# Will this change to a Trainium2 kernel pass its check?

The kernel runs 3 model parts in a row (ditl, mixerb, mamba370) on the 8 cores of one Trainium2 chip. It is written with Tile and Bass and kept as a source tree under src/, which a build step joins into one file. The check builds it, runs it in the instruction-level simulator with the race detector on, and compares the outputs with a reference. The source before the change passes.

## The change

~~~diff
--- a/src/common/memory_map.py
+++ b/src/common/memory_map.py
@@ -20,8 +20,6 @@
 _put("pick32", [128, 2, 32], F32, "boot", "boot")
 _put("pick", [128, 2, 32], BF16, "boot", "end")
 _put("b_v", [1, 128], BF16, "boot", "qkv")
-_put("rows", [1, 1536], BF16, "boot", "sum1")
-_put("w1", [1, 2, 384], BF16, "attn", "sum1")
 _put("one", [1, 1], F32, "boot", "end")
 _put("one_row", [1, 128], F32, "boot", "end")
 _put("stat_row", [1, 2, 32], F32, "fin", "sum0")
@@ -47,7 +45,7 @@
 _put("sq", [128, 8, 32], BF16, "proj", "end")
 _put("root", [128, 32], F32, "proj", "end")
 _put("stat2", [128, 64], F32, "attn", "attn")
-_put("w_mod_a", [128, 2048], BF16, "boot", "mod", at=16_384)
+_put("w_mod_a", [128, 2048], BF16, "boot", "mod", at=11_776)
 _put("w_mod_b", [128, 4096], BF16, "boot", "mod")
 _put("w_q", [128, 8, 128], BF16, "boot", "qkv")
 _put("w_k", [128, 8, 128], BF16, "boot", "qkv")
@@ -57,6 +55,7 @@
 _put("w_dn", [128, 4, 1024], BF16, "boot", "sum0")
 for _i in range(2):
     _put(f"g_t{_i}", [128, 768], BF16, "boot", "sum1")
+    _put(f"b_t{_i}", [128, 768], BF16, "boot", "sum1")
     _put(f"tu{_i}", [128, 2, 384], BF16, "boot", "sum1")
     _put(f"td{_i}", [128, 3, 256], BF16, "boot", "sum1")
     _put(f"cu{_i}", [128, 6, 384], BF16, "boot", "sum1")
@@ -64,7 +63,7 @@
 _put("w_in", [128, 8, 772], BF16, "boot", "min")
 _put("w_om", [128, 2, 1024], BF16, "boot", "mout")
 for _i in range(4):
-    _x = _put(f"x{_i}", [128, 1024], BF16, "boot", "norm1", at=111_744 if _i == 0 else None)
+    _x = _put(f"x{_i}", [128, 1024], BF16, "boot", "norm1", at=110_208 if _i == 0 else None)
 _put("xh", [128, 4, 1024], BF16, "norm1", "norm1")
 _put("hT", [128, 8, 512], BF16, "norm1", "qkv")
 _put("qT", [128, 512], BF16, "qkv", "attn")
@@ -126,7 +125,7 @@
 _put("y2", [128, 8, 32], BF16, "msum", "end")
 for _n in ("00", "01", "10", "11"):
     _put("y2_rows" + _n, [128, 512], BF16, "end", "end", at=BUFFERS["w_o"][0] if _n == "00" else None)
-_put("mod_all_a", [128, 8, 16], F32, "boot", "end", at=166_400)
+_put("mod_all_a", [128, 8, 16], F32, "boot", "end", at=164_864)
 _put("mod_all_b", [128, 8, 32], F32, "boot", "end")
 for _h in "ba":
     _put("mix_all_" + _h, [128, 8, 32], BF16, "boot", "end")
--- a/src/mamba370/layer.py
+++ b/src/mamba370/layer.py
@@ -6,9 +6,9 @@
     act, dve = prog.act, prog.dve
     with prog.section("mamba") as sec:
         warm.keep(prog, sec, GATE_BANK, 13)
+        u = {GET: proj.u_tile(prog, GET), PUT: proj.u_tile(prog, PUT)}
         m_rst, m_tok = norm.roots(prog, sec)
         m_dt = proj.dt(prog, sec)
-        u = {GET: proj.u_tile(prog, GET), PUT: proj.u_tile(prog, PUT)}
         softplus = decay.exponent(prog, sec, m_dt, m_tok)
         tables.load(prog, "silu")
         ub = {GET: proj.scale_u(prog, GET, u[GET], m_rst), PUT: proj.scale_u(prog, PUT, u[PUT])}
--- a/src/mixerb/config.py
+++ b/src/mixerb/config.py
@@ -5,10 +5,8 @@
 BLOCKS = (0, 1)
 G_C, B_C, B_UP, B_DN, B_TU = (0, 12), (6, 18), (24, 27), (30, 36), (42, 45)
 B_TD = (74, 76)
-B_T = (0, 768)
 MEAN, VAR, RSTD, SHIFT = 12, 13, 14, 16
 ROW_BANKS, STAT_BANK, X1_PAIRS, TURN_BANKS = (6, 7), 5, (3, 0), (2, 3)
-W1_BANK = 2
 ENTER_BANKS = (0, 3)
 WARM_ROWS = 0
 WARM_BANK = 4
--- a/src/mixerb/loads.py
+++ b/src/mixerb/loads.py
@@ -1,5 +1,5 @@
 from src.common.loading import matrix
-from src.mixerb.config import B_T, B_TD
+from src.mixerb.config import B_TD
 def vectors(ins):
     out = []
     for i in (0, 1):
@@ -9,13 +9,9 @@
     return out
 def block(prog, i):
     sb, ins = prog.sb, prog.ins
-    out = [(sb(f"g_t{i}"), [(sb(f"g_t{i}")[:], ins[f"mixerb_g_t{i}"][:].partition_broadcast(128))])]
+    out = [(sb(n), [(sb(n)[:], ins["mixerb_" + n][:].partition_broadcast(128))]) for n in (f"g_t{i}", f"b_t{i}")]
     keys = (("tu", f"w_tu{i}"), ("td", f"w_td{i}"), ("cu", f"w_c{i}up"), ("cd", f"w_c{i}down"))
     return out + [matrix(sb(f"{name}{i}"), ins["mixerb_" + key][:, :]) for name, key in keys]
-def rows(prog):
-    sb, ins = prog.sb, prog.ins
-    parts = [(B_T[i], 768, f"mixerb_b_t{i}") for i in (0, 1)]
-    return [(sb("rows"), [(sb("rows")[0:1, at : at + n], ins[name][:].unsqueeze(0)) for at, n, name in parts])]
 def spec():
     cores = ("core_a", "core_b", "hbm")
     out = {}
--- a/src/mixerb/token_mix.py
+++ b/src/mixerb/token_mix.py
@@ -1,18 +1,19 @@
 from concourse import mybir
 from src.common import tables
-from src.mixerb.config import B_T, B_TU, HALF, W1_BANK, X1_PAIRS
+from src.mixerb.config import B_TU, HALF, X1_PAIRS
 ACTF = mybir.ActivationFunctionType
 def mix(prog, sec, block, every, ready, free, read):
     nc, sb, banks = prog.nc, prog.sb, prog.banks
     pe, act = prog.pe, prog.act
-    h, u, tu, td, line, w1 = sb("ht"), sb("u"), sb(f"tu{block}"), sb(f"td{block}"), sb("rows"), sb("w1")
-    sec.hold(pe, h, tu, td, line, u, w1, every, sb("ident"))
+    h, u, tu, td, bias = sb("ht"), sb("u"), sb(f"tu{block}"), sb(f"td{block}"), sb(f"b_t{block}")
+    sec.hold(pe, h, tu, td, bias, u, every, sb("ident"))
     made = []
     pe.after(free)
     for m in range(3):
-        for n in range(2):
-            b = B_T[block] + n * HALF
-            nc.tensor.matmul(banks.wide(m, HALF)[:, n, :], w1[:, block, m * 128 : (m + 1) * 128], line[0:1, b : b + HALF], start=True, stop=False)
+        for j in range(2):
+            for n in range(2):
+                nc.tensor.matmul(banks.wide(m, HALF)[:, n, :], tu[:, j, m * 128 : (m + 1) * 128], bias[:, n * HALF : (n + 1) * HALF],
+                                 start=j == 0, stop=False)
     pe.after(*read)
     residual(prog, every, 0)
     for m in range(3):
@@ -46,15 +47,4 @@
             for q in range(4):
                 prog.nc.tensor.matmul(out[32 * q : 32 * q + 32, ft * 128 : (ft + 1) * 128], every[:, 4 * j + q, 3 * n + ft, :], prog.sb("ident")[:],
                                       start=ft == 0, stop=False, skip_group_check=True)
-def sums_of_up(prog, block):
-    nc, sb, pe, act, w1 = prog.nc, prog.sb, prog.pe, prog.act, prog.sb("w1")
-    tu, out = sb(f"tu{block}"), prog.banks.f32(W1_BANK)[0:1, 0:384]
-    with prog.section(f"w_tu_sums{block}") as sec:
-        for j in range(2):
-            inst = nc.tensor.matmul(out, sb("ones")[:, 0:1], tu[:, j, :], start=j == 0, stop=j == 1)
-        m = pe.up(inst)
-        sec.free(m, tu, sb("ones"))
-        act.after(m)
-        m = act.up(nc.scalar.copy(w1[:, block, :], out))
-        sec.free(m, w1, prog.banks.pair(W1_BANK // 2))
 
--- a/src/schedule.py
+++ b/src/schedule.py
@@ -9,7 +9,7 @@
 from src.mamba370 import out as mamba_out
 from src.mamba370 import output as mamba_output
 from src.mamba370 import setup as mamba_setup
-from src.mixerb import block, enter, sums, token_mix
+from src.mixerb import block, enter, sums
 from src.mixerb import loads as mixerb_loads
 from src.mixerb import output as mixerb_output
 def run(tc, ins, outs):
@@ -22,14 +22,15 @@
         mod.first(prog)
         prog.exchange.gather("mod_a", prog.sb("mod_mine_a"))
         load_own(prog)
-        load_ditl(prog)
-        ditl(prog)
+        ditl(prog, load_ditl(prog))
         mixer(prog)
         mamba(prog)
 def load_ditl(prog):
     vec = prog.sb("vec_b")
     vectors = vector_rows(vec, mixerb_loads.vectors(prog.ins)) + mamba_loads.vectors(prog, vec)
-    prog.stream.run("loads_ditl", ditl_loads.rest(prog) + mixerb_loads.rows(prog) + [(vec, vectors)])
+    *rest, down = ditl_loads.rest(prog)
+    prog.stream.run("loads_ditl", rest)
+    return [down, (vec, vectors)]
 def load_own(prog):
     vec = prog.sb("vec_b")
     prog.read_rank("pool")
@@ -39,7 +40,7 @@
     prog.read_rank("sp")
     loads = mixerb_loads.block(prog, 1) + mamba_loads.all_of(prog) + mamba_loads.own_values(prog)
     prog.stream.run("loads_later", loads, after=prog.sb("y0_all_b"))
-def ditl(prog):
+def ditl(prog, later):
     sb, exchange = prog.sb, prog.exchange
     consts.columns(prog, "m", 7)
     consts.columns(prog, "a", 7)
@@ -50,6 +51,7 @@
     exchange.gather("mod_b", sb("mod_mine_b"))
     for half in "ba":
         exchange.scatter("mix_" + half, sb("mixT_" + half))
+    prog.stream.run("loads_down", later, after=sb("mix_all_a"))
     mod.add_rest(prog)
     own.biases(prog)
     consts.later(prog)
@@ -66,7 +68,6 @@
     exchange.gather("y0_b", sb("y0_b")[:, 0:6, :])
     enter.stats(prog, 0, sb("y0_b"))
     exchange.gather_rows("stat0", sb("stat_row"))
-    token_mix.sums_of_up(prog, 0)
     exchange.let_pass("y0_all_b")
     exchange.gather("y0_rest", sb("y0_b")[:, 6:8, :])
 def mixer(prog):
@@ -75,7 +76,6 @@
     block.run(prog, 0, sb("y0_all_b"))
     exchange.scatter("partm0", sb("partm0"))
     ffn.down(prog, "a")
-    token_mix.sums_of_up(prog, 1)
     sums.add(prog, 0, sb("x2_own"))
     exchange.gather("x2", sb("x2_own"))
     enter.stats(prog, 1, sb("x2_own"))
~~~

## Review

The change swaps the rows and w1 tiles for b_t0 and b_t1, moves three fixed addresses and splits loads_ditl. How does src/common/memory_map.py place tiles, and which tiles have fixed addresses there?

~~~text
$ cat -n src/common/memory_map.py | sed -n '1,80p'
1	from concourse import mybir
2	from src.common.phases import PHASE
3	F32, BF16 = mybir.dt.float32, mybir.dt.bfloat16
4	SLAB = 212_000
5	BUFFERS = {}
6	_at = {"next": 0}
7	def _put(name, shape, dtype, born, dies, at=None):
8	    size = 4 if dtype == F32 else 2
9	    for d in shape[1:]:
10	        size *= d
11	    off = _at["next"] if at is None else at
12	    BUFFERS[name] = (off, shape, dtype, PHASE[born], PHASE[dies])
13	    _at["next"] = off + size + -size % 32
14	    return _at["next"]
15	_put("ident", [128, 128], BF16, "boot", "end", at=0)
16	_put("zeros", [128, 512], BF16, "boot", "end")
17	_put("steps", [128, 384], BF16, "boot", "end")
18	_put("mask3", [128, 384], BF16, "boot", "end")
19	_put("ones", [128, 128], BF16, "boot", "end")
20	_put("pick32", [128, 2, 32], F32, "boot", "boot")
21	_put("pick", [128, 2, 32], BF16, "boot", "end")
22	_put("b_v", [1, 128], BF16, "boot", "qkv")
23	_put("rows", [1, 1536], BF16, "boot", "sum1")
24	_put("w1", [1, 2, 384], BF16, "attn", "sum1")
25	_put("one", [1, 1], F32, "boot", "end")
26	_put("one_row", [1, 128], F32, "boot", "end")
27	_put("stat_row", [1, 2, 32], F32, "fin", "sum0")
28	_put("rms_row", [1, 1, 32], F32, "sum1", "sum1")
29	_put("ones_row", [1, 512], BF16, "boot", "end")
30	_put("vec_a", [22, 128], BF16, "boot", "attn")
31	_put("vec_m", [48, 128], BF16, "boot", "mod")
32	_put("vec_b", [78, 128], BF16, "boot", "attn")
33	_put("col_a", [128, 22], F32, "boot", "end")
34	_put("col_m", [128, 48], F32, "boot", "qkv")
35	_put("col_b", [128, 78], F32, "boot", "end")
36	_put("eps", [128, 2], F32, "boot", "end")
37	_put("heads", [128, 12], BF16, "boot", "end")
38	_put("skip", [128, 4], F32, "boot", "end")
39	_put("cond_in", [1, 128], BF16, "boot", "mod")
40	_put("cond", [128, 1], BF16, "mod", "mod")
41	_put("mod_mine_a", [128, 16], F32, "mod", "mod")
42	_put("mod_mine_b", [128, 32], F32, "mod", "mod")
43	_put("mod", [128, 48], F32, "norm1", "end")
44	_put("stat1", [128, 4, 16], F32, "norm1", "norm1")
45	_put("gated", [128, 2, 8], F32, "norm1", "end")
46	_put("cen", [128, 8, 32], F32, "proj", "end")
47	_put("sq", [128, 8, 32], BF16, "proj", "end")
48	_put("root", [128, 32], F32, "proj", "end")
49	_put("stat2", [128, 64], F32, "attn", "attn")
50	_put("w_mod_a", [128, 2048], BF16, "boot", "mod", at=16_384)
51	_put("w_mod_b", [128, 4096], BF16, "boot", "mod")
52	_put("w_q", [128, 8, 128], BF16, "boot", "qkv")
53	_put("w_k", [128, 8, 128], BF16, "boot", "qkv")
54	_put("w_v", [128, 8, 128], BF16, "boot", "qkv")
55	_put("w_o", [128, 8, 1024], BF16, "boot", "proj")
56	_put("w_up", [128, 8, 512], BF16, "boot", "ffn")
57	_put("w_dn", [128, 4, 1024], BF16, "boot", "sum0")
58	for _i in range(2):
59	    _put(f"g_t{_i}", [128, 768], BF16, "boot", "sum1")
60	    _put(f"tu{_i}", [128, 2, 384], BF16, "boot", "sum1")
61	    _put(f"td{_i}", [128, 3, 256], BF16, "boot", "sum1")
62	    _put(f"cu{_i}", [128, 6, 384], BF16, "boot", "sum1")
63	    _put(f"cd{_i}", [128, 3, 768], BF16, "boot", "sum1")
64	_put("w_in", [128, 8, 772], BF16, "boot", "min")
65	_put("w_om", [128, 2, 1024], BF16, "boot", "mout")
66	for _i in range(4):
67	    _x = _put(f"x{_i}", [128, 1024], BF16, "boot", "norm1", at=111_744 if _i == 0 else None)
68	_put("xh", [128, 4, 1024], BF16, "norm1", "norm1")
69	_put("hT", [128, 8, 512], BF16, "norm1", "qkv")
70	_put("qT", [128, 512], BF16, "qkv", "attn")
71	_put("kT", [128, 512], BF16, "qkv", "attn")
72	_put("val", [128, 4, 128], BF16, "qkv", "attn")
73	for _i in range(4):
74	    _put(f"prob{_i}", [128, 512], BF16, "attn", "attn")
75	for _i in range(4):
76	    _put(f"probT{_i}", [128, 4, 128], BF16, "attn", "attn")
77	for _i in range(2):
78	    _put(f"mix{_i}", [128, 128], BF16, "attn", "attn")
79	_put("xo", [64, 1024], BF16, "boot", "norm1")
80	_put("xoT", [128, 8, 64], F32, "norm1", "proj")
~~~

The lines place each tile right after the one before, padded to 32 bytes, with fixed addresses for ident, w_mod_a and x0 so far. Which tiles follow on lines 81 to 160, and which of them carry fixed or borrowed addresses?

~~~text
$ cat -n src/common/memory_map.py | sed -n '81,160p'
81	for _h in "ba":
82	    _put("mixT_" + _h, [128, 8, 32], BF16, "attn", "proj")
83	    _put("x1_" + _h, [128, 8, 32], F32, "proj", "sum1")
84	    _put("x1h_" + _h, [128, 8, 32], BF16, "proj", "proj")
85	    _put("h2_" + _h, [128, 8, 32], BF16, "proj", "ffn")
86	    _put("y0_" + _h, [128, 8, 32], BF16, "fin", "min")
87	_put("diag", [128, 18, 128], BF16, "boot", "mixing")
88	_put("ub", [128, 4, 260], BF16, "boot", "min")
89	for _h in "ba":
90	    _put("hid_" + _h, [128, 4, 256], BF16, "ffn", "sum0", at=_x - 8192 if _h == "b" else None)
91	    _put("part_" + _h, [128, 8, 8, 32], BF16, "ffn", "tok1")
92	_put("y0_rows_b", [128, 2, 1024], BF16, "fin", "tok1", at=BUFFERS["hT"][0])
93	_put("y0_rows_a", [128, 2, 1024], BF16, "fin", "end")
94	_put("ht", [128, 2, 768], BF16, "tok0", "tok1", at=BUFFERS["w_mod_a"][0])
95	_put("u", [128, 3, 768], BF16, "tok0", "tok1")
96	_put("x1m", [128, 2, 768], BF16, "tok0", "sum1")
97	_put("xc", [128, 2, 768], BF16, "chan0", "chan1")
98	_put("hidm", [128, 3, 256], BF16, "chan0", "chan1")
99	_put("hc", [128, 6, 256], BF16, "chan0", "chan1", at=BUFFERS["prob0"][0])
100	_put("xn", [128, 768], BF16, "tok0", "tok1")
101	for _i in range(2):
102	    _put(f"partm{_i}", [128, 8, 6, 32], BF16, f"chan{_i}", f"sum{_i}")
103	_put("x2_own", [128, 6, 32], BF16, "sum0", "sum0")
104	_put("y1", [128, 6, 32], BF16, "sum1", "end")
105	_put("y1_rows", [128, 2, 768], BF16, "min", "end", at=BUFFERS["prob0"][0])
106	_put("row_stats", [128, 6], F32, "tok0", "tok1", at=BUFFERS["stat2"][0])
107	_put("stat3", [128, 2, 20], F32, "tok0", "chan1", at=BUFFERS["stat1"][0])
108	_put("uc", [128, 4, 256], BF16, "min", "mixing", at=BUFFERS["w_o"][0])
109	_put("rst", [128, 256], F32, "min", "min")
110	_put("tok", [128, 2], F32, "min", "min")
111	_put("gu", [128, 2, 256], F32, "min", "min")
112	_put("sg", [128, 2, 256], BF16, "min", "mixing")
113	for _n in ("dt_pre", "dt_low", "dt", "a", "neg_run"):
114	    _put(_n, [128, 2, 4], F32, "min", "mixing")
115	_put("a_parts", [128, 2, 2, 4], BF16, "min", "mixing")
116	_put("rate", [128, 4], F32, "min", "mixing")
117	_put("fade", [128, 4, 384], BF16, "min", "mixing")
118	_put("link", [128, 384], BF16, "min", "mixing")
119	_put("lf", [128, 4, 384], BF16, "mixing", "mixing")
120	_put("vdt", [128, 2, 256], BF16, "mixing", "mixing")
121	for _n in ("m2", "m2g", "sqm"):
122	    _put(_n, [128, 2, 256], BF16, "mixing", "mout")
123	_put("partu", [128, 8, 9, 32], BF16, "mout", "msum")
124	_put("rst2", [128, 32], F32, "msum", "msum")
125	_put("tmp2", [128, 8, 32], F32, "msum", "msum")
126	_put("y2", [128, 8, 32], BF16, "msum", "end")
127	for _n in ("00", "01", "10", "11"):
128	    _put("y2_rows" + _n, [128, 512], BF16, "end", "end", at=BUFFERS["w_o"][0] if _n == "00" else None)
129	_put("mod_all_a", [128, 8, 16], F32, "boot", "end", at=166_400)
130	_put("mod_all_b", [128, 8, 32], F32, "boot", "end")
131	for _h in "ba":
132	    _put("mix_all_" + _h, [128, 8, 32], BF16, "boot", "end")
133	    _put("h2_all_" + _h, [128, 8, 8, 32], BF16, "boot", "end")
134	    _put("part_all_" + _h, [128, 8, 8, 32], BF16, "boot", "end")
135	_put("y0_all_a", [128, 8, 8, 32], BF16, "boot", "end")
136	_put("y0_all_b", [128, 8, 6, 32], BF16, "boot", "end")
137	_put("y0_rest_b", [128, 8, 2, 32], BF16, "boot", "end")
138	_put("stat_all", [1, 2, 8, 32], F32, "boot", "end")
139	_put("rms_all", [1, 1, 8, 32], F32, "boot", "end")
140	_put("partm_all", [128, 8, 6, 32], BF16, "boot", "end")
141	_put("x2_all", [128, 8, 6, 32], BF16, "boot", "end")
142	_put("y1_all", [128, 8, 6, 32], BF16, "boot", "end")
143	_put("partu_all", [128, 8, 9, 32], BF16, "boot", "end")
~~~

By these offsets b_t0 and b_t1 push w_om to end at byte 110,144, below x0 at 110,208; ub ends at 163,488, below mod_all_a at 164,864. Open hazards: shared bytes, late vec_b and w_dn in the load queue, PSUM bank order and the u_tile order in mamba. Where in src/schedule.py are vec_b and w_dn consumed?

~~~text
$ cat -n src/schedule.py | sed -n '1,80p'
1	from src.common import consts
2	from src.common.program import Program
3	from src.common.loading import vector_rows
4	from src.ditl import loads as ditl_loads
5	from src.ditl import attention, ffn, finish, mod, norm1, output, own, proj, qkv
6	from src.mamba370 import layer as mamba_layer
7	from src.mamba370 import loads as mamba_loads
8	from src.mamba370 import norm as mamba_norm
9	from src.mamba370 import out as mamba_out
10	from src.mamba370 import output as mamba_output
11	from src.mamba370 import setup as mamba_setup
12	from src.mixerb import block, enter, sums, token_mix
13	from src.mixerb import loads as mixerb_loads
14	from src.mixerb import output as mixerb_output
15	def run(tc, ins, outs):
16	    prog = Program(tc, ins, outs)
17	    with tc.manual_schedule(), prog.exchange.open() as handle:
18	        prog.exchange.attach(handle)
19	        prog.stream.run("loads_vectors", ditl_loads.vectors(prog), "act")
20	        prog.stream.run("loads_first", ditl_loads.first(prog))
21	        consts.first(prog)
22	        mod.first(prog)
23	        prog.exchange.gather("mod_a", prog.sb("mod_mine_a"))
24	        load_own(prog)
25	        load_ditl(prog)
26	        ditl(prog)
27	        mixer(prog)
28	        mamba(prog)
29	def load_ditl(prog):
30	    vec = prog.sb("vec_b")
31	    vectors = vector_rows(vec, mixerb_loads.vectors(prog.ins)) + mamba_loads.vectors(prog, vec)
32	    prog.stream.run("loads_ditl", ditl_loads.rest(prog) + mixerb_loads.rows(prog) + [(vec, vectors)])
33	def load_own(prog):
34	    vec = prog.sb("vec_b")
35	    prog.read_rank("pool")
36	    loads = ditl_loads.sliced(prog, consts.dram(prog.nc)) + [(vec, mamba_loads.own_taps(prog, vec))]
37	    prog.stream.run("loads_own", loads, "pool")
38	def load_later(prog):
39	    prog.read_rank("sp")
40	    loads = mixerb_loads.block(prog, 1) + mamba_loads.all_of(prog) + mamba_loads.own_values(prog)
41	    prog.stream.run("loads_later", loads, after=prog.sb("y0_all_b"))
42	def ditl(prog):
43	    sb, exchange = prog.sb, prog.exchange
44	    consts.columns(prog, "m", 7)
45	    consts.columns(prog, "a", 7)
46	    mod.add_ones(prog)
47	    norm1.normalize(prog)
48	    qkv.project(prog)
49	    attention.attend(prog)
50	    exchange.gather("mod_b", sb("mod_mine_b"))
51	    for half in "ba":
52	        exchange.scatter("mix_" + half, sb("mixT_" + half))
53	    mod.add_rest(prog)
54	    own.biases(prog)
55	    consts.later(prog)
56	    for half in "ba":
57	        proj.project(prog, half)
58	        exchange.gather("h2_" + half, sb("h2_" + half))
59	    consts.columns(prog, "b", 7)
60	    prog.stream.run("loads_block0", mixerb_loads.block(prog, 0), after=sb("h2_all_b"))
61	    ffn.up(prog, "b")
62	    ffn.down(prog, "b")
63	    exchange.scatter("part_b", sb("part_b"))
64	    ffn.up(prog, "a")
65	    finish.finish(prog, "b")
66	    exchange.gather("y0_b", sb("y0_b")[:, 0:6, :])
67	    enter.stats(prog, 0, sb("y0_b"))
68	    exchange.gather_rows("stat0", sb("stat_row"))
69	    token_mix.sums_of_up(prog, 0)
70	    exchange.let_pass("y0_all_b")
71	    exchange.gather("y0_rest", sb("y0_b")[:, 6:8, :])
72	def mixer(prog):
73	    sb, exchange = prog.sb, prog.exchange
74	    load_later(prog)
75	    block.run(prog, 0, sb("y0_all_b"))
76	    exchange.scatter("partm0", sb("partm0"))
77	    ffn.down(prog, "a")
78	    token_mix.sums_of_up(prog, 1)
79	    sums.add(prog, 0, sb("x2_own"))
80	    exchange.gather("x2", sb("x2_own"))
~~~

The layout lines gave the bytes but not the loading code. Which files of src/ define the stream and its run function?

~~~text
$ grep -rnE 'def |^class ' src/common
src/common/partials.py:1:def add_up(prog, out, parts, begun=False):
src/common/warm.py:1:def fill(prog, out, n):
src/common/warm.py:5:def keep(prog, sec, bank, n):
src/common/arena.py:4:def _bytes(shape, dtype):
src/common/arena.py:9:def check_plan():
src/common/arena.py:16:class Arena:
src/common/arena.py:17:    def __init__(self, nc):
src/common/arena.py:26:    def __getitem__(self, name):
src/common/banks.py:4:class Banks:
src/common/banks.py:5:    def __init__(self, nc):
src/common/banks.py:7:    def pair(self, i):
src/common/banks.py:9:    def f32(self, bank):
src/common/banks.py:11:    def b16(self, bank):
src/common/banks.py:13:    def wide(self, i, cols):
src/common/stream.py:2:class Queue:
src/common/stream.py:3:    def __init__(self, tc, name, engine):
src/common/stream.py:8:class Stream:
src/common/stream.py:9:    def __init__(self, prog):
src/common/stream.py:13:    def run(self, name, loads, queue="sp", after=None):
src/common/tables.py:2:def load(prog, name):
src/common/lanes.py:3:class Lane:
src/common/lanes.py:4:    def __init__(self, tc, name, engine):
src/common/lanes.py:7:    def up(self, inst):
src/common/lanes.py:11:    def after(self, *marks):
src/common/lanes.py:15:class Section:
src/common/lanes.py:16:    def __init__(self, prog, name):
src/common/lanes.py:18:    def __enter__(self):
src/common/lanes.py:24:    def free(self, mark, *tensors):
src/common/lanes.py:26:    def hold(self, lane, *tensors):
src/common/lanes.py:28:    def loaded(self, sem, count, *tensors):
src/common/lanes.py:30:    def __exit__(self, kind, value, trace):
src/common/lanes.py:38:def make_lanes(tc):
src/common/mlp.py:4:def up_gelu(prog, sec, w, tiles, hid, bias, banks, ready=None, free=()):
src/common/mlp.py:21:def down_parts(prog, sec, w, hid, part, made, groups, whole=None, free=()):
src/common/memory_map.py:7:def _put(name, shape, dtype, born, dies, at=None):
src/common/consts.py:7:def dram(nc):
src/common/consts.py:9:def first(prog):
src/common/consts.py:26:def later(prog):
src/common/consts.py:37:def columns(prog, name, bank, table=None):
src/common/elementwise.py:1:def along(v, n):
(76 lines in all)
~~~

The schedule shows consts.columns with name b on line 59, likely the reader of vec_b, and ffn.down on lines 62 and 77. The list places run in src/common/stream.py. How does run queue its loads, count its semaphore and treat after?

~~~text
$ cat -n src/common/stream.py | sed -n '1,50p'
1	RING = {"sp": 12, "act": 4, "pool": 4}
2	class Queue:
3	    def __init__(self, tc, name, engine):
4	        self.engine = engine
5	        self.sems = [tc.alloc_semaphore(f"stream_{name}{i}") for i in range(RING[name])]
6	        self.paced = tc.alloc_semaphore(f"paced_{name}")
7	        self.issued, self.landed = 0, [0] * RING[name]
8	class Stream:
9	    def __init__(self, prog):
10	        self.prog = prog
11	        tc, nc = prog.tc, prog.nc
12	        self.queues = {n: Queue(tc, n, e) for n, e in (("sp", nc.sync), ("act", nc.scalar), ("pool", nc.gpsimd))}
13	    def run(self, name, loads, queue="sp", after=None):
14	        q, done = self.queues[queue], {}
15	        start = list(q.landed)
16	        with self.prog.tc.tile_critical(name=name, done=done):
17	            if after is not None:
18	                q.engine.keepalive_nop([q.engine.lower_ap(after[:])]).then_inc(q.paced, 1)
19	                done[(q.paced, 1)] = [after[:]]
20	            for tensor, pieces in loads:
21	                i = q.issued % len(q.sems)
22	                if q.landed[i] > start[i]:
23	                    q.engine.wait_ge(q.sems[i], q.landed[i] - start[i])
24	                for dst, src in pieces:
25	                    q.engine.dma_start(dst, src).then_inc(q.sems[i], 16)
26	                    q.landed[i] += 16
27	                done.setdefault((q.sems[i], q.landed[i] - start[i]), []).append(tensor[:])
28	                q.issued += 1
~~~

Stream.run rotates over 12 semaphores on sp, and lists each tensor under a count relative to the start of that run. The order around mix_all_a stays open. Where does src/ name let_pass, scatter, keepalive_nop or lower_ap?

~~~text
$ grep -rnE 'let_pass|def scatter|def gather|keepalive_nop|clobber_nop|lower_ap|"vec_b"|"col_b"|"w_dn"|mix_all_' src
src/ditl/proj.py:11:    w, mix, mod = sb("w_o"), sb("mix_all_" + half), view(prog)
src/ditl/ffn.py:21:        down_parts(prog, sec, sb("w_dn"), hid, sb("part_" + half), None, DOWN)
src/ditl/loads.py:29:    return [(mod, parts)] + [matrix(sb(name), ins["ditl_" + key][:, :]) for name, key in (("w_o", "w_o"), ("w_up", "w_up"), ("w_dn", "w_down"))]
src/mixerb/sums.py:9:    x1, parts, bias = sb("x1m"), sb("partm_all"), sb("col_b")[:, B_DN[block] : B_DN[block] + FT]
src/mixerb/sums.py:22:        sec.free(m, out, prog.banks.pair(SUM_BANK // 2), sb("col_b"))
src/mixerb/channel_norm.py:9:    x1, xc, hc, st, col = sb("x1m"), sb("xc"), sb("hc"), sb("stat3"), sb("col_b")
src/mixerb/channel_mix.py:7:    bias = sb("col_b")[:, B_UP[block] : B_UP[block] + 3]
src/mixerb/channel_mix.py:12:    sec.hold(prog.act, sb("col_b"), hid)
src/mixerb/token_mix.py:27:                                                bias=sb("col_b")[:, b : b + 1])))
src/mixerb/token_mix.py:29:    sec.hold(act, sb("col_b"), u)
src/schedule.py:30:    vec = prog.sb("vec_b")
src/schedule.py:34:    vec = prog.sb("vec_b")
src/schedule.py:70:    exchange.let_pass("y0_all_b")
src/schedule.py:83:    exchange.let_pass("x2_all")
src/schedule.py:94:    exchange.let_pass("y1_all")
src/common/stream.py:18:                q.engine.keepalive_nop([q.engine.lower_ap(after[:])]).then_inc(q.paced, 1)
src/common/names.py:3:    "mix_b": "mix_all_b", "mix_a": "mix_all_a",
src/common/memory_map.py:32:_put("vec_b", [78, 128], BF16, "boot", "attn")
src/common/memory_map.py:35:_put("col_b", [128, 78], F32, "boot", "end")
src/common/memory_map.py:57:_put("w_dn", [128, 4, 1024], BF16, "boot", "sum0")
src/common/memory_map.py:132:    _put("mix_all_" + _h, [128, 8, 32], BF16, "boot", "end")
src/common/exchange.py:15:    def gather(self, name, mine):
src/common/exchange.py:18:    def scatter(self, name, mine):
src/common/exchange.py:21:    def gather_rows(self, name, mine):
src/common/exchange.py:23:    def let_pass(self, buffer):
src/common/exchange.py:25:        nc.gpsimd.keepalive_nop([nc.gpsimd.lower_ap(self.prog.sb(buffer)[:])])
src/mamba370/norm.py:13:    nc, dve, w, col = prog.nc, prog.dve, prog.sb("w_in"), prog.sb("col_b")
src/mamba370/layer.py:41:            g, s = mixing.gate(prog, i, sb("col_b")[:, G_O + i : G_O + i + 1], m, m_sg)
src/mamba370/layer.py:47:                                "fade", "link", "lf", "vdt", "m2", "m2g", "sqm", "diag", "col_b", "ident")]
src/mamba370/setup.py:6:    diag, col, ub, skip = sb("diag"), sb("col_b"), sb("ub"), sb("skip")
~~~

The list shows w_dn last in ditl_loads.rest at src/ditl/loads.py line 29, so the split picks w_dn, and col_b readers start in mixer and mamba files. keepalive_nop on mix_all_a remains open. How does src/common/exchange.py issue a scatter?

~~~text
$ cat -n src/common/exchange.py | sed -n '1,60p'
1	from src.common.names import BUFFER
2	class Exchange:
3	    def __init__(self, prog):
4	        self.prog = prog
5	        self.slot = {name: i for i, name in enumerate(BUFFER)}
6	    def open(self):
7	        outs = [self.prog.sb(name)[:] for name in dict.fromkeys(BUFFER.values())]
8	        return self.prog.tc.collective(replica_groups=[list(range(8))], sems=len(BUFFER), shared_outs=outs)
9	    def attach(self, handle):
10	        self.handle = handle
11	    def _send(self, name, mine, **pattern):
12	        sem, every = self.handle.sems[self.slot[name]], self.prog.sb(BUFFER[name])
13	        inc = self.handle.remote_dma_broadcast_einops(every[:], mine[:], remote_sem=sem, **pattern)
14	        self.handle.wait_inc(sem, inc, acquire=[every[:]])
15	    def gather(self, name, mine):
16	        dims = " ".join("abcd"[: len(mine.shape) - 1])
17	        self._send(name, mine, repeat=f"R p {dims} -> S p R {dims}")
18	    def scatter(self, name, mine):
19	        dims = " ".join("abcd"[: len(mine.shape) - 2])
20	        self._send(name, mine, rearrange=f"R p S {dims} -> S p R {dims}")
21	    def gather_rows(self, name, mine):
22	        self._send(name, mine, repeat="R p w t -> S p w R t")
23	    def let_pass(self, buffer):
24	        nc = self.prog.nc
25	        nc.gpsimd.keepalive_nop([nc.gpsimd.lower_ap(self.prog.sb(buffer)[:])])
~~~

Exchange sends with remote_dma_broadcast_einops and then calls wait_inc with the whole destination as acquire. PSUM groups stay open. What do the lines of token_mix.py show of free, ready, read and the stop flags?

~~~text
$ cat -n src/mixerb/token_mix.py | sed -n '1,60p'
1	from concourse import mybir
2	from src.common import tables
3	from src.mixerb.config import B_T, B_TU, HALF, W1_BANK, X1_PAIRS
4	ACTF = mybir.ActivationFunctionType
5	def mix(prog, sec, block, every, ready, free, read):
6	    nc, sb, banks = prog.nc, prog.sb, prog.banks
7	    pe, act = prog.pe, prog.act
8	    h, u, tu, td, line, w1 = sb("ht"), sb("u"), sb(f"tu{block}"), sb(f"td{block}"), sb("rows"), sb("w1")
9	    sec.hold(pe, h, tu, td, line, u, w1, every, sb("ident"))
10	    made = []
11	    pe.after(free)
12	    for m in range(3):
13	        for n in range(2):
14	            b = B_T[block] + n * HALF
15	            nc.tensor.matmul(banks.wide(m, HALF)[:, n, :], w1[:, block, m * 128 : (m + 1) * 128], line[0:1, b : b + HALF], start=True, stop=False)
16	    pe.after(*read)
17	    residual(prog, every, 0)
18	    for m in range(3):
19	        for j in range(2):
20	            pe.after(ready[j] if m == 0 else None)
21	            for n in range(2):
22	                inst = nc.tensor.matmul(banks.wide(m, HALF)[:, n, :], tu[:, j, m * 128 : (m + 1) * 128], h[:, j, n * HALF : (n + 1) * HALF],
23	                                        start=False, stop=j == 1)
24	        act.after(pe.up(inst))
25	        b = B_TU[block] + m
26	        made.append(act.up(nc.scalar.activation(u[:, m, :].rearrange("p (n f) -> p n f", n=2), banks.wide(m, HALF), ACTF.Gelu_apprx_tanh,
27	                                                bias=sb("col_b")[:, b : b + 1])))
28	    tables.load(prog, "exp")
29	    sec.hold(act, sb("col_b"), u)
30	    pe.after(made[0])
31	    residual(prog, every, 1)
32	    parts = [(j, n, banks.wide(X1_PAIRS[j], HALF)[:, n, :]) for j in range(2) for n in range(2)]
33	    mixed = []
34	    for m in range(3):
35	        pe.after(made[m])
36	        for j, n, out in parts:
37	            inst = nc.tensor.matmul(out, td[:, m, j * 128 : (j + 1) * 128], u[:, m, n * HALF : (n + 1) * HALF], start=False, stop=m == 2,
38	                                    skip_group_check=True)
39	            if m == 2 and n == 1:
40	                mixed.append(pe.up(inst))
41	    return mixed
42	def residual(prog, every, j):
43	    for n in range(2):
44	        out = prog.banks.wide(X1_PAIRS[j], HALF)[:, n, :]
45	        for ft in range(3):
46	            for q in range(4):
47	                prog.nc.tensor.matmul(out[32 * q : 32 * q + 32, ft * 128 : (ft + 1) * 128], every[:, 4 * j + q, 3 * n + ft, :], prog.sb("ident")[:],
48	                                      start=ft == 0, stop=False, skip_group_check=True)
49	def sums_of_up(prog, block):
50	    nc, sb, pe, act, w1 = prog.nc, prog.sb, prog.pe, prog.act, prog.sb("w1")
51	    tu, out = sb(f"tu{block}"), prog.banks.f32(W1_BANK)[0:1, 0:384]
52	    with prog.section(f"w_tu_sums{block}") as sec:
53	        for j in range(2):
54	            inst = nc.tensor.matmul(out, sb("ones")[:, 0:1], tu[:, j, :], start=j == 0, stop=j == 1)
55	        m = pe.up(inst)
56	        sec.free(m, tu, sb("ones"))
57	        act.after(m)
58	        m = act.up(nc.scalar.copy(w1[:, block, :], out))
59	        sec.free(m, w1, prog.banks.pair(W1_BANK // 2))
~~~

Bank addresses decide whether the two column halves of wide share a bank. What bytes do wide, pair and f32 return in src/common/banks.py?

~~~text
$ cat -n src/common/banks.py | sed -n '1,30p'
1	from concourse import mybir
2	F32, BF16 = mybir.dt.float32, mybir.dt.bfloat16
3	WORDS = 512
4	class Banks:
5	    def __init__(self, nc):
6	        self.pairs = [nc.alloc_psum_tensor(f"pair{i}", [128, 2 * WORDS], F32) for i in range(4)]
7	    def pair(self, i):
8	        return self.pairs[i]
9	    def f32(self, bank):
10	        return self.pairs[bank // 2][:, bank % 2 * WORDS : (bank % 2 + 1) * WORDS]
11	    def b16(self, bank):
12	        return self.f32(bank).bitcast(BF16)
13	    def wide(self, i, cols):
14	        return self.pairs[i][:].rearrange("p (b c) -> p b c", b=2)[:, :, :cols]
~~~

Halves n=0 and n=1 of wide lie in different banks, since a pair has 1024 words and a bank 512, so the new j loop gives each bank start at j=0 and stays in order. Does any code of consts.py before columns for b read vec_b or use sp?

~~~text
$ cat -n src/common/consts.py | sed -n '1,60p'
1	import numpy as np
2	from concourse import mybir
3	from src.common import tables
4	ALU = mybir.AluOpType
5	NEVER = -1e30
6	EPSILONS = (1e-6, 1e-5)
7	def dram(nc):
8	    return nc.inline_tensor(np.eye(256, dtype=np.float32), name="const_eye")
9	def first(prog):
10	    nc, sb, pool = prog.nc, prog.sb, prog.pool
11	    with prog.section("consts_first") as sec:
12	        ident = sb("ident")
13	        pool.after(pool.up(nc.gpsimd.memset(ident[:], 1.0)))
14	        m = pool.up(nc.gpsimd.affine_select(ident[:], ident[:], [[-1, 128]], ALU.is_equal, 0.0, 0, 1))
15	        sec.free(m, ident)
16	        m = pool.up(nc.gpsimd.memset(sb("zeros")[:], 0.0))
17	        sec.free(m, sb("zeros"))
18	        for i, eps in enumerate(EPSILONS):
19	            m = pool.up(nc.gpsimd.memset(sb("eps")[:, i : i + 1], eps))
20	        sec.free(m, sb("eps"))
21	        for name in ("ones_row", "one", "one_row"):
22	            m = pool.up(nc.gpsimd.memset(sb(name)[:], 1.0))
23	            sec.free(m, sb(name))
24	        m = pool.up(nc.gpsimd.memset(sb("ones")[:], 1.0))
25	        sec.free(m, sb("ones"))
26	def later(prog):
27	    nc, sb, pool = prog.nc, prog.sb, prog.pool
28	    steps, mask = sb("steps"), sb("mask3")
29	    with prog.section("consts_later") as sec:
30	        nc.gpsimd.memset(mask[:], 0.0)
31	        pool.after(pool.up(nc.gpsimd.memset(steps[:], 1.0)))
32	        nc.gpsimd.affine_select(steps[:, 0:128], steps[:, 0:128], [[1, 128]], ALU.is_ge, 0.0, 0, -1)
33	        for c in (0, 256):
34	            nc.gpsimd.affine_select(mask[:, c : c + 128], mask[:, c : c + 128], [[1, 128]], ALU.is_ge, NEVER, 0, -1)
35	        m = pool.up(nc.gpsimd.tensor_copy(sb("pick")[:], sb("pick32")[:]))
36	        sec.free(m, steps, mask, sb("pick"), sb("pick32"))
37	def columns(prog, name, bank, table=None):
38	    nc, pe, act = prog.nc, prog.pe, prog.act
39	    vec, col = prog.sb("vec_" + name), prog.sb("col_" + name)
40	    n, pair = vec.shape[0], prog.banks.pair(bank // 2)
41	    out = prog.banks.b16(bank)[:, 0:n]
42	    with prog.section("columns_" + name) as sec:
43	        if table:
44	            tables.load(prog, table)
45	        m = pe.up(nc.tensor.transpose(out, vec[:], prog.sb("ident")[0:n, 0:n]))
46	        sec.free(m, vec, prog.sb("ident"))
47	        act.after(m)
48	        m = act.up(nc.scalar.activation(col[:], out, mybir.ActivationFunctionType.Copy))
49	        sec.free(m, col, pair)
~~~

Lines 9 to 36 read neither vec_b nor sp; vec_b is read on line 45, which the schedule traces after loads_down. Reordered u_tile in mamba is still open. The marks and banks of the moved call lie in the projection file. What banks do u_tile, dt and scale_u of src/mamba370/proj.py use, and which waits stand before their matmuls?

~~~text
$ cat -n src/mamba370/proj.py | sed -n '1,70p'
1	from concourse import mybir
2	from src.common.elementwise import across
3	from src.mamba370.config import DT_BANK, GATE_BANK, HEADS, KT, T, U_BANKS, W_DT, W_GATE, W_U
4	ALU = mybir.AluOpType
5	def dt(prog, sec):
6	    nc, sb, pe = prog.nc, prog.sb, prog.pe
7	    y, w, out = sb("y1_all"), sb("w_in"), prog.banks.f32(DT_BANK)
8	    for j in range(2):
9	        for q in range(4):
10	            for ft in range(KT):
11	                inst = nc.tensor.matmul(out[32 * q : 32 * q + 32, j * HEADS : (j + 1) * HEADS], y[:, 4 * j + q, ft, :], w[:, ft, W_DT : W_DT + HEADS],
12	                                        start=ft == 0, stop=ft == KT - 1)
13	    sec.hold(pe, y, w)
14	    return pe.up(inst)
15	def channels(prog, out, first):
16	    nc, pe, y, w = prog.nc, prog.pe, prog.sb("y1_all"), prog.sb("w_in")
17	    for ft in range(KT):
18	        inst = nc.tensor.matmul(out, w[:, ft, first : first + 128], y[:, :, ft, :], start=ft == 0, stop=ft == KT - 1)
19	    return pe.up(inst)
20	def u_tile(prog, tile):
21	    return channels(prog, prog.banks.f32(U_BANKS[tile])[:, 0:T], W_U[tile])
22	def gates(prog):
23	    out = prog.banks.f32(GATE_BANK)
24	    for i in range(2):
25	        m = channels(prog, out[:, i * T : (i + 1) * T], W_GATE + 128 * i)
26	    return m
27	def scale_u(prog, tile, *ready):
28	    nc, sb, dve = prog.nc, prog.sb, prog.dve
29	    dve.after(*ready)
30	    return dve.up(nc.vector.tensor_tensor(sb("ub")[:, tile, 3 : 3 + T], prog.banks.f32(U_BANKS[tile])[:, 0:T], sb("rst")[:], ALU.mult))
31	def scale_gates(prog, *ready):
32	    nc, sb, dve = prog.nc, prog.sb, prog.dve
33	    dve.after(*ready)
34	    src = prog.banks.f32(GATE_BANK)[:, 0 : 2 * T].rearrange("p (i t) -> p i t", i=2)
35	    return dve.up(nc.vector.tensor_tensor(sb("gu")[:], src, across(sb("rst")[:], 2), ALU.mult))
~~~

Which numbers do the bank names take in the config, and which files use them?

~~~text
$ grep -rnE '[A-Z]+_BANKS?\b|\.pairs?\b|\.after\(' src/mamba370
src/mamba370/mixing.py:3:from src.mamba370.config import GET, HEADS, LINK_BANK, MIX_BANKS, PUT, T, TURN_BANK, VAL
src/mamba370/mixing.py:7:    uc, out = sb("uc"), prog.banks.f32(LINK_BANK)
src/mamba370/mixing.py:8:    pe.after(*ready)
src/mamba370/mixing.py:11:    dve.after(m)
src/mamba370/mixing.py:15:    uc, bank = sb("uc"), prog.banks.b16(TURN_BANK)
src/mamba370/mixing.py:16:    pe.after(*ready)
src/mamba370/mixing.py:21:    dve.after(m, m_dt)
src/mamba370/mixing.py:29:    dve.after(*ready)
src/mamba370/mixing.py:34:        nc.tensor.matmul(prog.banks.f32(MIX_BANKS[i])[:, 0:T], sb("diag")[:, 16 + i, :], sb("uc")[:, VAL + i, :], start=True, stop=True)
src/mamba370/mixing.py:37:    out, vdt, lf = prog.banks.f32(MIX_BANKS[i]), sb("vdt"), sb("lf")
src/mamba370/mixing.py:38:    pe.after(*ready)
src/mamba370/mixing.py:47:    dve.after(*ready)
src/mamba370/mixing.py:48:    m = dve.up(nc.vector.tensor_tensor(m2[:, i, :], prog.banks.f32(MIX_BANKS[i])[:, 0:T], sb("sg")[:, i, :], ALU.mult))
src/mamba370/mixing.py:49:    act.after(m)
src/mamba370/mixing.py:51:    dve.after(m)
src/mamba370/proj.py:3:from src.mamba370.config import DT_BANK, GATE_BANK, HEADS, KT, T, U_BANKS, W_DT, W_GATE, W_U
src/mamba370/proj.py:7:    y, w, out = sb("y1_all"), sb("w_in"), prog.banks.f32(DT_BANK)
src/mamba370/proj.py:21:    return channels(prog, prog.banks.f32(U_BANKS[tile])[:, 0:T], W_U[tile])
src/mamba370/proj.py:23:    out = prog.banks.f32(GATE_BANK)
src/mamba370/proj.py:29:    dve.after(*ready)
src/mamba370/proj.py:30:    return dve.up(nc.vector.tensor_tensor(sb("ub")[:, tile, 3 : 3 + T], prog.banks.f32(U_BANKS[tile])[:, 0:T], sb("rst")[:], ALU.mult))
src/mamba370/proj.py:33:    dve.after(*ready)
src/mamba370/proj.py:34:    src = prog.banks.f32(GATE_BANK)[:, 0 : 2 * T].rearrange("p (i t) -> p i t", i=2)
src/mamba370/norm.py:3:from src.mamba370.config import ENTER_BANK, EPS, FT, G_A, SOURCE, T
src/mamba370/norm.py:5:SPREAD_BANK, TOK_BANK = 0, 1
src/mamba370/norm.py:9:        m = rms_stats(prog, sec, y1[:], row[:], SOURCE, EPS, ENTER_BANK)
src/mamba370/norm.py:19:                dve.after(last)
src/mamba370/norm.py:27:    tall = prog.banks.f32(TOK_BANK)
src/mamba370/norm.py:31:    m = pe.up(nc.tensor.matmul(prog.banks.f32(SPREAD_BANK)[:, 0:T], sb("one_row")[:], row, start=True, stop=True))
src/mamba370/norm.py:33:    dve.after(m_tok)
src/mamba370/norm.py:35:    dve.after(m)
src/mamba370/norm.py:36:    return dve.up(nc.vector.tensor_copy(rst[:], prog.banks.f32(SPREAD_BANK)[:, 0:T])), m_tok
src/mamba370/config.py:12:ENTER_BANK, DT_BANK = 0, 2
src/mamba370/config.py:13:U_BANKS = (3, 4, 5, 6)
src/mamba370/config.py:14:GATE_BANK = 7
src/mamba370/config.py:15:CONV_BANKS = (0, 1, 4, 5)
src/mamba370/config.py:16:RUN_BANK, DECAY_BANKS, LINK_BANK, TURN_BANK, MIX_BANKS = 6, (2, 3), 6, 4, (0, 1)
src/mamba370/config.py:17:OUT, SS_BANK, SUM_BANK = ((2, (0, 1)), (3, (2, 3)), (5, (4, 5)), (7, (6, 7))), 6, 2
src/mamba370/config.py:18:WARM_BANK = 4
src/mamba370/layer.py:3:from src.mamba370.config import GATE_BANK, GET, G_O, HEADS, PUT, VAL
(79 lines in all)
~~~

U_BANKS are 3 to 6; DT_BANK 2, SPREAD 0 and TOK 1 are disjoint from them. Each hazard named has lines that close it. Does the changed kernel pass the check?

## Verdict

1. Memory: rows and w1 (4608 bytes) go, b_t0 and b_t1 (1536 each) come. stat2 ends at 10048 below w_mod_a 11776, w_om at 110144 below x0 110208, ub at 163488 below mod_all_a 164864; the shared_outs end at 208896, under SLAB 212000. ht to hidm end at 27136 and uc to y2 stay in w_o and w_up, so no later tile reaches b_t0 (64512) or b_t1 (79872).
2. Bias: the sum over j and partitions of tu times the broadcast b_t equals the old w1 times b_t. Halves of wide are separate banks, each starting at j=0.
3. Load queue: w_dn is last in rest (loads.py line 29). sp waits for mix_all_a, whose sends are traced earlier. vec_b is read in columns_b, w_dn in ffn.down, both traced later, so no cycle. consts.later uses neither.
4. mamba: u_tile writes in U_BANKS, 3 to 6; roots use 0 and 1, dt 2. scale_u for GET waits for u and m_rst.
5. The load order weighs most; it comes out safe.

Forecast: passes.

## The check

~~~text
tile_stack_ditl_mixerb_mamba370.py: 56 modules, 1760 lines
Relative error of output 0 in the simulator: 2.312e-03
Relative error of output 1 in the simulator: 5.191e-03
Relative error of output 2 in the simulator: 6.729e-03
1 passed
~~~

## What the pass rests on

The check passed with output errors 2.312e-03, 5.191e-03 and 6.729e-03. The traced place of loads_down ahead of columns_b now looks like the order that decides vec_b. Are the two schedule lines, loads_down and columns_b, unique?

~~~text
$ grep -rnE 'loads_down|columns\(prog, "b"|add_rest\(prog\)|own_taps|vector_rows|def vectors' src
src/ditl/mod.py:41:def add_rest(prog):
src/ditl/loads.py:2:from src.common.loading import matrix, vector_rows
src/ditl/loads.py:4:def vectors(prog):
src/ditl/loads.py:10:        (sb("vec_m"), vector_rows(sb("vec_m"), [(ins["ditl_b_mod"], 0, 48)])),
src/ditl/loads.py:11:        (sb("vec_a"), vector_rows(sb("vec_a"), [(ins["ditl_" + name], row, n) for name, row, n in names])),
src/mixerb/loads.py:3:def vectors(ins):
src/schedule.py:3:from src.common.loading import vector_rows
src/schedule.py:30:    vectors = vector_rows(vec, mixerb_loads.vectors(prog.ins)) + mamba_loads.vectors(prog, vec)
src/schedule.py:37:    loads = ditl_loads.sliced(prog, consts.dram(prog.nc)) + [(vec, mamba_loads.own_taps(prog, vec))]
src/schedule.py:54:    prog.stream.run("loads_down", later, after=sb("mix_all_a"))
src/schedule.py:55:    mod.add_rest(prog)
src/schedule.py:61:    consts.columns(prog, "b", 7)
src/common/loading.py:7:def vector_rows(tile, parts):
src/mamba370/loads.py:2:from src.common.loading import matrix, tiles_of, vector_rows
src/mamba370/loads.py:4:def vectors(prog, vec):
src/mamba370/loads.py:6:    out = vector_rows(vec, [(ins["mamba370_g_a"], G_A, 8), (ins["mamba370_g_o"], G_O, 2)])
src/mamba370/loads.py:10:def own_taps(prog, vec):
~~~

The search put loads_down on line 54 of src/schedule.py and columns_b on line 61, each once, but did not show which rows of vec_b own_taps fills; that stays unread. If loads_down is traced just behind columns_b, does the check report a read of unwritten bytes of vec_b?

The late load is safe because loads_down is traced on line 54, before columns_b on line 61. Tile then makes the transpose of vec_b wait for the loaded count. With loads_down traced after columns_b, Tile orders the load behind the transpose instead. The tensor engine should read rows of vec_b that only loads_down fills, such as the mixerb bias rows, while they are unwritten. w_dn is still loaded ahead of ffn.down, so that order stays as it was.

~~~diff
--- a/src/schedule.py
+++ b/src/schedule.py
@@ -51,7 +51,6 @@
     exchange.gather("mod_b", sb("mod_mine_b"))
     for half in "ba":
         exchange.scatter("mix_" + half, sb("mixT_" + half))
-    prog.stream.run("loads_down", later, after=sb("mix_all_a"))
     mod.add_rest(prog)
     own.biases(prog)
     consts.later(prog)
@@ -59,6 +58,7 @@
         proj.project(prog, half)
         exchange.gather("h2_" + half, sb("h2_" + half))
     consts.columns(prog, "b", 7)
+    prog.stream.run("loads_down", later, after=sb("mix_all_a"))
     prog.stream.run("loads_block0", mixerb_loads.block(prog, 0), after=sb("h2_all_b"))
     ffn.up(prog, "b")
     ffn.down(prog, "b")
~~~

The kernel likely builds, and the simulator stops with a bad read: an uninitialized read of vec_b by the transpose in columns_b. No race report and no deadlock are expected.

~~~text
tile_stack_ditl_mixerb_mamba370.py: 56 modules, 1760 lines
E   concourse.bass_interp.WorkerFailure: Worker process crashed during simulation: 1 (exit code 1), 2 (exit code 1), 3 (exit code 1), 4 (exit code 1), 5 (exit code 1), 6 (exit code 1), 7 (exit code 1), 8 (exit code 1)
E   Worker 1 raised bass_rust.NonfiniteError: pair3 has 8960 nan elements, 89.74358974358975%
E   caused by RuntimeError: in instruction I-1126: OpDebugInfo(OpDebugInfoData { op_name: None, tensorizer_id: None, filename: Some("tile_stack_ditl_mixerb_mamba370.py"), lineno: Some(248), bass_funcname: Some("common_consts__columns"), kernel_name: Some("test_tile_stack_ditl_mixerb_mamba370:timed_kernel"), 
E   (The other workers' errors are in this exception's `raised`, and on stderr.)
1 failed
~~~

## Why

In src/schedule.py the change moves vec_b rows from loads_ditl to loads_down on the sp queue, behind mix_all_a, but still traces that load ahead of consts.columns for b, which transposes vec_b; that version passed. With loads_down traced just behind that call, the run failed with NonfiniteError in common_consts__columns: pair3 held 8960 nan elements, 70 x 128 where vec_b is [78, 128], which fits a transpose of rows not yet loaded. The runs do not isolate the new addresses, bias matmuls, u_tile calls or late w_dn.

The try's forecast slipped in the kind of report: it named an uninitialized read of vec_b; the check reported nan in pair3.

In these runs the kernel held where the load of these vec_b rows was traced ahead of the transpose that reads them, and failed where it was traced behind.

Read before the verdict: src/common/memory_map.py:1-80, src/common/memory_map.py:81-160, src/schedule.py:1-80, src/common/stream.py:1-50, src/common/exchange.py:1-60, src/mixerb/token_mix.py:1-60, src/common/banks.py:1-30, src/common/consts.py:1-60, src/mamba370/proj.py:1-70.
